# Will this change to a Trainium2 kernel pass its check?

The kernel runs 3 model parts in a row (fnetb, mingru, cerebras) on the 8 cores of one Trainium2 chip. It is written with Tile and Bass and kept as a source tree under src/, which a build step joins into one file. The check builds it, runs it in the instruction-level simulator with the race detector on, and compares the outputs with a reference. The source before the change passes.

## The change

~~~diff
--- a/src/cerebras/dense.py
+++ b/src/cerebras/dense.py
@@ -35,7 +35,7 @@
         for q in range(4):
             mm(q, f)
     wait(c.PE, c.act, counts[2])
-    for q in range(4):
+    for q in (2, 3, 1, 0):
         mm(q, 4)
         v = c.pe.by(mm(q, 5))
         eng, tick = ((c.ACT, c.act), (c.DVE, c.dve))[q % 2]
--- a/src/plan.py
+++ b/src/plan.py
@@ -20,8 +20,8 @@
     tables, up, down, gates, sides = fnetb.tables(ins), fnetb.up(ins), fnetb.down(ins), mingru.gates(ins), mingru.sides(ins)
     gated, gated_down, heads, dense = mingru.up(ins), mingru.down(ins), cerebras.heads(ins), cerebras.dense(ins)
     rows = [*tables, *small[:3], *up[:1], *small[3:7], *up[1:2], *small[7:11], *up[2:3], *small[11:16], *up[3:4], *small[16:], *up[4:]]
-    rows += [*keys(0, 2), *down, *keys(2, 7), *gates[:5], *early(0, 2), *gates[5:], *sides, *keys(7, 10), *early(2, 8)]
-    rows += [*gated, *keys(10, 13), *gated_down, *keys(13, 16), *later(8, 16), *heads[:6]]
-    rows += [*heads[6:], ("rows",), *dense]
+    rows += [*keys(0, 2), *down, *keys(2, 7), *gates, *sides[:3], *early(0, 2), *sides[3:], *keys(7, 10), *early(2, 8)]
+    rows += [("ends",), *gated, *keys(10, 13), *gated_down, *keys(13, 16), *heads[:7], ("shared2",), *later(8, 16)]
+    rows += [("rows",), *heads[7:], *dense]
     core.stream.list(rows)
 
--- a/src/schedule.py
+++ b/src/schedule.py
@@ -17,6 +17,7 @@
     plan.stream(c)
     c.turned, c.keys = [], Keys(c)
     gathers = [c.nc.dram_tensor(f"gather{i}", [1024, 768], BF) for i in (0, 1)]
+    c.marks = {"ends": (c.links.ends, 16), "shared2": (c.links.shared[2], 16)}
     with c.section("all layers"):
         fnet_layer(c)
         gates_part(c, gathers[0])
@@ -94,9 +95,9 @@
     carry.exchange(c, joined)
     c.stream.pump()
     prepared = trail.prepare(c, sided)
-    c.keys.flip("aaaaaaaa")
+    c.keys.flip("aaaaaaaaaaaa")
     counts = trail.trail(c, carry.combine(c, carry.receive(c)), prepared)
-    warm(c, 30)
+    warm(c, 10)
     c.stream.pump()
     product = lambda s: out.product(c, s, "go", 6, lambda f: (c.dve, counts[s, f]), "out_bias")
     sums.send(c, 2, product(1))
@@ -134,7 +135,7 @@
         c.keys.flip("ad"[c.keys.n % 2])
         c.stream.pump()
     normalized = intake.normalize(c, arrived)
-    warm(c, 40)
+    warm(c, 24)
     ready = intake.flip(c, normalized)
     warm(c, 12)
     q, k = heads.query_and_key(c, ready)
~~~

## Review

The diff adds c.marks in src/schedule.py and the rows ("ends",) and ("shared2",) in src/plan.py. Which lines of src/ read c.marks, the "rows" row, links.ends and links.shared, and where do the stream and key pumps live?

~~~text
$ grep -rnE 'marks|"rows"|\bends\b|shared|def (pump|list|flip|stream|warm|later|early|keys)\b|class (Stream|Keys)' src
src/schedule.py:123:    c.marks["rows"] = (c.pool, v)
src/common/sums.py:42:    c.links.to_pair(c.links.shared[e], c.links.lent, xt[:, 1], xt[:, 0])
src/common/sums.py:44:    return [ready, [c.links.shared[e].now]]
src/common/flip.py:11:def flip(core, xt, counts, gain, bias=None):
src/common/flip.py:12:    c, rows, ident = core, core.mem["rows"], core.mem["ident"]
src/common/norm.py:47:    c, st, rows = core, core.mem["stat" + of], core.mem["rows" + of]
src/common/warm.py:2:def warm(core, n, i=7):
src/common/core.py:24:        self.marks = {}
src/common/stream.py:16:class Stream:
src/common/stream.py:21:    def list(self, rows):
src/common/stream.py:34:    def pump(self):
src/common/stream.py:45:            if row[0] in c.marks:
src/common/stream.py:46:                wait(c.SP, *c.marks[row[0]])
src/common/stream.py:47:            return row[0] in c.marks
src/common/shared.py:4:    "send": ("act", 12288, (128, 768), BF), "rows": ("act", 13824, (128, 768), BF), "keep": ("act", 15360, (128, 768), BF),
src/common/columns.py:9:    def list(self, names):
src/common/exchange.py:15:        self.pair, self.shared = ([tick(f"{n}{e}") for e in range(4)] for n in ("pair", "shared"))
src/common/exchange.py:16:        self.ends, self.mix, self.x, self.parts = (tick(n) for n in ("ends_in", "mix_in", "x_in", "parts_in"))
src/fnetb/finish.py:27:        ins = c.ACT.activation(mem["rows"][:, at], mem["keep"][:, at], SQUARE, scale=768**-0.5, accum_out=total[:, h : h + 1])
src/fnetb/finish.py:32:    c.holds(c.act, *c.names("rows", "square_sums", "keep"))
src/plan.py:3:from src.common import columns, consts, shared
src/plan.py:9:    for table in (consts.PLAN, columns.PLAN, shared.PLAN, fnetb.TENSORS, mingru.TENSORS, cerebras.TENSORS):
src/plan.py:12:def stream(core):
src/plan.py:25:    rows += [*heads[6:], ("rows",), *dense]
src/mingru/gates.py:36:    return scan.ends(c)
src/mingru/scan.py:13:def ends(core):
src/mingru/carry.py:28:    c.links.gather(c.links.ends, mem["steps_t"][:], mem["step_t"][:])
src/mingru/carry.py:35:    wait(c.PE, *c.links.ends.now)
src/mingru/carry.py:57:    ends, _ = in_order(c, c.mem["last"], 12)
src/mingru/carry.py:59:    v = c.dve.by(V.tensor_tensor(second, entering, ends[:, 0:6], op=A.mult))
src/mingru/carry.py:61:    v = c.dve.by(V.tensor_tensor(second, second, ends[:, 6:12], op=A.add))
src/cerebras/intake.py:14:def flip(core, counts):
src/cerebras/widen.py:21:def flip(core, ready):
src/cerebras/plan.py:19:def keys(ins, first, last):
src/cerebras/keys.py:4:class Keys:
src/cerebras/keys.py:7:    def flip(self, engines):
~~~

That grep pointed to src/common/stream.py lines 16 to 47, where a row named in c.marks makes SP wait. How does pump admit a row, what stops it, and what guards the destination bytes of each load?

~~~text
$ cat -n src/common/stream.py | sed -n '1,75p'
1	from src.common.arena import REGION
2	from src.common.tick import Tick, wait, waits
3	UNIT, UNITS, SEMS, DEPTH = 1536, REGION["ring"][1] // 1536, 24, 6
4	RUN = 512
5	class Load:
6	    def __init__(self, name, source, shape, units, at):
7	        self.name, self.source, self.shape, self.units, self.at = name, source, shape, units, at
8	        self.tensor, self.landed, self.ready, self.freed = None, None, 0, None
9	    def pieces(self):
10	        out, source = self.tensor[:], self.source
11	        if 2 * self.shape[-1] < 2 * RUN:
12	            return [(out, source, None)]
13	        if len(self.shape) == 3:
14	            return [(out[:, i, :], source[:, i, :], RUN) for i in range(self.shape[1])]
15	        return [(out, source, RUN)]
16	class Stream:
17	    def __init__(self, core):
18	        self.core, self.landed = core, [Tick(core.tc, f"load{i}") for i in range(SEMS)]
19	        self.rows, self.loads, self.by_name, self.next, self.head, self.issued = [], [], {}, 0, 0, 0
20	        self.flying = []
21	    def list(self, rows):
22	        for row in rows:
23	            if callable(row) or len(row) != 4:
24	                self.rows.append(row)
25	                continue
26	            name, source, shape, units = row
27	            if self.head % UNITS + units > UNITS:
28	                self.head += UNITS - self.head % UNITS
29	            load = Load(name, source, shape, units, self.head)
30	            self.head += units
31	            self.rows.append(load)
32	            self.loads.append(load)
33	            self.by_name[name] = load
34	    def pump(self):
35	        while self.next < len(self.rows) and self.write(self.rows[self.next]):
36	            self.next += 1
37	    def write(self, row):
38	        c = self.core
39	        if isinstance(row, Load):
40	            return self.ring_load(row)
41	        if callable(row):
42	            row()
43	            return True
44	        if len(row) == 1:
45	            if row[0] in c.marks:
46	                wait(c.SP, *c.marks[row[0]])
47	            return row[0] in c.marks
48	        if row[4] not in c.free:
49	            return False
50	        self.hold()
51	        waits(c.SP, c.free[row[4]])
52	        tick = c.cached[len(self.flying) % len(c.cached)]
53	        self.flying.append((tick, tick.by(c.SP.dma_start(out=row[3], in_=row[1]), 16)))
54	        c.holds(tick, row[2])
55	        return True
56	    def hold(self):
57	        if len(self.flying) >= DEPTH:
58	            wait(self.core.SP, *self.flying[-DEPTH])
59	    def ring_load(self, load):
60	        c, i = self.core, self.issued
61	        over = [x for x in self.loads[:i] if x.at < load.at + load.units - UNITS and x.at + x.units > load.at - UNITS]
62	        if i >= SEMS:
63	            over.append(self.loads[i - SEMS])
64	        if any(x.freed is None for x in over):
65	            return False
66	        self.hold()
67	        load.tensor = c.mem.place(load.name, "ring", load.at % UNITS * UNIT, load.shape)
68	        for x in over:
69	            wait(c.SP, c.pe, x.freed)
70	        load.landed = self.landed[i % SEMS]
71	        for out, source, run in load.pieces():
72	            load.ready = load.landed.by(c.SP.dma_start(out=out, in_=source, max_dma_last_dim=run), 16)
73	        self.flying.append((load.landed, load.ready))
74	        c.holds(load.landed, load.tensor)
75	        self.issued += 1
~~~

Stream lines 3 to 75 show that a marked row makes SP wait, an unmarked row or an unfreed ring slot stops the pump, and DEPTH 6 bounds flying loads. The marks use links.ends and links.shared[2] at 16. What increments those two, and on which queues, in src/common/exchange.py?

~~~text
$ cat -n src/common/exchange.py | sed -n '1,75p'
1	from concourse.libnrt import PhysicalAddress
2	from concourse.replica_groups import get_dma_mask_from_physical, logical_to_physical_core_id
3	from src.common.tick import Tick, wait
4	ARMS = 128
5	def route(arm, rank):
6	    there = PhysicalAddress.from_phys(logical_to_physical_core_id(arm.logical - arm.logical % 8 + rank))
7	    return dict(pid=there.pnc, routing_id=there.rid, dma_engine_mask=get_dma_mask_from_physical(arm.pa.phys, there.phys))
8	def engines(to):
9	    return bin(to["dma_engine_mask"]).count("1")
10	class Links:
11	    def __init__(self, core):
12	        tick = lambda name: Tick(core.tc, name, fresh=True)
13	        self.core = core
14	        self.sent, self.lent, self.cast, self.read = (tick(n) for n in ("sent", "lent", "cast", "read"))
15	        self.pair, self.shared = ([tick(f"{n}{e}") for e in range(4)] for n in ("pair", "shared"))
16	        self.ends, self.mix, self.x, self.parts = (tick(n) for n in ("ends_in", "mix_in", "x_in", "parts_in"))
17	        self.rows, self.slices = tick("rows_in"), tick("slices_in")
18	        self.hello = tick("hello")
19	        self.root = [tick(f"root{i}") for i in range(3)]
20	        self.reads = dict.fromkeys(range(8), 0)
21	    def to_pair(self, arrived, read, theirs, mine):
22	        c = self.core
23	        for arm in c.POOL.switch_core_id(n=ARMS):
24	            c.POOL.remote_dma(theirs, mine, arrived.sem, read.sem, **route(arm, arm.logical % 8 ^ 1))
25	        arrived.arrives(16)
26	        read.arrives(16)
27	        return c.pool.by(c.POOL.nop())
28	    def gather(self, arrived, theirs, mine):
29	        self.broadcast(arrived, theirs, mine, repeat="R p f -> S p R f")
30	    def broadcast(self, arrived, theirs, mine, **pattern):
31	        c, G = self.core, self.core.POOL
32	        G.remote_dma_broadcast_einops(theirs, mine, arrived.sem, self.cast.sem, **pattern)
33	        self.cast.arrives(G.remote_dma_broadcast_local_sem_inc)
34	        arrived.arrives(16)
35	        wait(G, *self.cast.now)
36	        c.pool.by(G.nop())
37	    def arms(self, send, landed=None, settle=True):
38	        c, after = self.core, dict(self.reads)
39	        for arm in c.POOL.switch_core_id(n=ARMS):
40	            rank = arm.logical % 8
41	            sent = send(arm, rank)
42	            after[rank] = self.reads[rank] + sent
43	            if sent and settle:
44	                c.POOL.wait_ge(self.read.sem, after[rank])
45	            if landed:
46	                landed(rank)
47	        self.reads = after
48	        return c.pool.by(c.POOL.nop())
49	    def scatter(self, arrived, ranks, theirs, mine):
50	        send = lambda arm, rank: sum(self.transfer(arm, s, arrived, theirs[:, rank], mine(s)) for s in ranks)
51	        return self.arms(send, settle=False)
52	    def transfer(self, arm, rank, arrived, theirs, mine):
53	        to = route(arm, rank)
54	        self.core.POOL.remote_dma(theirs, mine, arrived.sem, self.read.sem, **to)
55	        return engines(to)
56	    def fan_out(self, arrived, theirs, mine):
57	        G, transfer = self.core.POOL, self.transfer
58	        send = lambda arm, rank: sum(transfer(arm, r, arrived, theirs, mine(r)) for r in range(8)) if rank == 0 else 0
59	        return self.arms(send, lambda rank: G.wait_ge(arrived.sem, 16 if rank < 4 else 8))
60	    def to_root(self, i, theirs, mine):
61	        G, arrived = self.core.POOL, self.root[i]
62	        send = lambda arm, rank: self.transfer(arm, 0, arrived, theirs(rank), mine)
63	        return self.arms(send, lambda rank: G.wait_ge(arrived.sem, 96) if rank == 0 else None)
64	    def greet(self):
65	        c, t = self.core, self.core.mem["hello"]
66	        v = c.dve.by(c.DVE.memset(t[:, 0:8], 0.0))
67	        wait(c.POOL, c.dve, v)
68	        send = lambda arm, rank: self.transfer(arm, rank ^ 1, self.hello, t[:, 8:16], t[:, 0:8])
69	        self.arms(send, lambda rank: c.POOL.wait_ge(self.hello.sem, 16))
70	        c.holds(c.dve, t)
71	        c.holds(c.pool, t)
~~~

The diff's third file is src/schedule.py, where the marks, the pumps, the key flips and the warm counts stand. In what program order do the pumps, key flips and exchanges come there up to gates_part?

~~~text
$ cat -n src/schedule.py | sed -n '10,89p'
10	from src.common.warm import warm
11	from src.fnetb import angles, columns, config as fnetb, down, finish, tables, tokens, up
12	from src.mingru import biases, carry, config as mingru, gates, out, sides, trail, up as gated
13	F = mybir.ActivationFunctionType
14	def run(tc, ins, outs):
15	    c = Core(tc, ins, outs)
16	    plan.place(c)
17	    plan.stream(c)
18	    c.turned, c.keys = [], Keys(c)
19	    gathers = [c.nc.dram_tensor(f"gather{i}", [1024, 768], BF) for i in (0, 1)]
20	    with c.section("all layers"):
21	        fnet_layer(c)
22	        gates_part(c, gathers[0])
23	        gated_part(c)
24	        attention(c, hand_over(c), gathers[1])
25	        dense_part(c, gathers)
26	    for out, gathered in zip(outs, gathers):
27	        stores.store(c, out[:, :], gathered[:, :])
28	    stores.store(c, outs[2][:, :], c.mem["all_y"][:].rearrange("p r d -> p (r d)"))
29	def fnet_layer(c):
30	    consts.load(c)
31	    tables.load(c)
32	    c.stream.pump()
33	    consts.build(c)
34	    c.rank = c.DVE.partition_id()
35	    warm(c, 36)
36	    c.links.greet()
37	    preload.prepare(c)
38	    angles.turn(c, 0)
39	    angles.turn(c, 1)
40	    for k in range(8):
41	        if k + 2 < 8:
42	            angles.turn(c, k + 2)
43	        tokens.add(c, k)
44	    ready = tokens.evacuate(c)
45	    sums.send(c, 0, columns.product(c, 1, ready))
46	    columns.product(c, 0, ready)
47	    c.columns.build()
48	    biases.build(c)
49	    preload.preload(c, F.Gelu_apprx_tanh)
50	    summed = sums.receive(c, 0)
51	    c.stream.pump()
52	    xt = c.mem["xt0"]
53	    ready = turn_over(c, 0, summed, fnetb.EPS, True, xt, fnetb.GAIN, fnetb.BIAS, flips="", idle=24)
54	    hid = up.up(c, xt, ready)
55	    c.stream.pump()
56	    sums.send(c, 1, down.product(c, 1, xt, hid))
57	    down.product(c, 0, xt, hid)
58	def turn_over(c, e, ready, eps, centred, xt, gain, bias=None, keep=None, flips="", idle=0):
59	    pieces = norm.halves(c)
60	    v = norm.stats(c, pieces, eps, centred, ready, keep)
61	    c.keys.flip(flips)
62	    warm(c, idle)
63	    flipped = flip(c, xt, norm.scale(c, pieces, centred, v), gain, bias)
64	    warm(c, 12)
65	    return sums.share(c, e, xt, flipped)
66	def gates_part(c, gather):
67	    mem = c.mem
68	    tables.spread_rows(c)
69	    summed = sums.receive(c, 1)
70	    c.stream.pump()
71	    c.keys.flip("aaaa")
72	    v = norm.stats(c, norm.halves(c), fnetb.EPS, True, summed)
73	    kept = finish.rows(c, v)
74	    c.keys.flip("aaaa")
75	    v = finish.mean_square(c, kept, mingru.EPS)
76	    pieces = [mem["keep"][:, 384 * h : 384 * h + 384] for h in (0, 1)]
77	    wait(c.ACT, c.dve, kept[1])
78	    c.keys.flip("aaa")
79	    warm(c, 20)
80	    scaled = norm.scale(c, pieces, False, v)
81	    flipped = flip(c, mem["xt1"], scaled, mingru.GAIN)
82	    warm(c, 12)
83	    ready = sums.share(c, 1, mem["xt1"], flipped)
84	    c.links.to_root(0, lambda r: gather[128 * r : 128 * r + 128, :], mem["keep"][:])
85	    c.holds(c.pool, mem["keep"], gather)
86	    c.holds(c.dve, mem["keep"])
87	    c.holds(c.act, mem["keep"])
88	    preload.preload(c, F.Sigmoid)
89	    waits(c.PE, ready[0])
~~~

The order up to gates_part is now printed: pumps stand at lines 32, 51, 55 and 70, and exchange.py lines 28 to 34 announce 16 arrivals per broadcast. Where do the later pumps, flips, exchanges and the "rows" mark of src/schedule.py stand?

~~~text
$ cat -n src/schedule.py | sed -n '89,168p'
89	    waits(c.PE, ready[0])
90	    begun = sides.begin(c, mem["xt1"])
91	    waits(c.PE, ready[1])
92	    joined = carry.join(c, gates.forget_and_feed(c, mem["xt1"], lambda f: None))
93	    sided = sides.end(c, mem["xt1"], begun)
94	    carry.exchange(c, joined)
95	    c.stream.pump()
96	    prepared = trail.prepare(c, sided)
97	    c.keys.flip("aaaaaaaa")
98	    counts = trail.trail(c, carry.combine(c, carry.receive(c)), prepared)
99	    warm(c, 30)
100	    c.stream.pump()
101	    product = lambda s: out.product(c, s, "go", 6, lambda f: (c.dve, counts[s, f]), "out_bias")
102	    sums.send(c, 2, product(1))
103	    product(0)
104	def gated_part(c):
105	    mem = c.mem
106	    c.keys.flip("aaaaaa")
107	    summed = sums.receive(c, 2)
108	    c.stream.pump()
109	    ready = turn_over(c, 2, summed, mingru.EPS, False, mem["xt0"], mingru.MLP_GAIN, keep=mem["keep"], flips="aaaa", idle=12)
110	    counts = gated.up(c, mem["xt0"], ready)
111	    c.stream.pump()
112	    product = lambda s: out.product(c, s, "md", 8, lambda f: (c.dve, counts[f // 2, s]))
113	    sums.send(c, 3, product(1))
114	    product(0)
115	def hand_over(c):
116	    summed = sums.receive(c, 3)
117	    a, d = sums.copy(c, 0, c.mem["keep"], [n for _, n in summed])
118	    wait(c.POOL, c.act, a)
119	    wait(c.POOL, c.dve, d)
120	    keep = c.mem["keep"]
121	    c.stream.pump()
122	    v = c.links.fan_out(c.links.rows, c.mem["row_in"][:], lambda r: keep[64 * (r % 2) : 64 * (r % 2) + 64, :])
123	    c.marks["rows"] = (c.pool, v)
124	    c.sliced = c.links.fan_out(c.links.slices, c.mem["x_slice"][:], lambda r: keep[:, 192 * (r % 4) : 192 * (r % 4) + 192])
125	    c.holds(c.pool, *c.names("keep", "row_in", "x_slice"))
126	    return v
127	def attention(c, arrived, gather):
128	    mem = c.mem
129	    prepare.build(c)
130	    c.links.to_root(1, lambda r: gather[128 * r : 128 * r + 128, :], mem["keep"][:])
131	    c.holds(c.pool, mem["keep"])
132	    c.stream.pump()
133	    while c.keys.n < BANKS:
134	        c.keys.flip("ad"[c.keys.n % 2])
135	        c.stream.pump()
136	    normalized = intake.normalize(c, arrived)
137	    warm(c, 40)
138	    ready = intake.flip(c, normalized)
139	    warm(c, 12)
140	    q, k = heads.query_and_key(c, ready)
141	    v = heads.value(c)
142	    preload.preload(c, F.Exp)
143	    multiplied = scores.multiply(c, q, k)
144	    scored = scores.cached(c, c.keys, q)
145	    new = scores.new(c, multiplied)
146	    c.stream.pump()
147	    d, a, spread = weights.rows(c, scored, new)
148	    mix.new(c, spread, v)
149	    mixed = mix.cached(c, weights.columns(c, d, a))
150	    preload.preload(c, F.Gelu_apprx_tanh)
151	    mix.exchange(c, mixed)
152	def dense_part(c, gathers):
153	    output.exchange(c, output.project(c))
154	    c.holds(c.pool, gathers[1])
155	    c.stream.pump()
156	    warm(c, 90)
157	    dense.down(c, dense.up(c, widen.flip(c, widen.normalize(c))))
158	    last.finish(c)
~~~

Pumps follow at lines 95, 100, 108, 111, 121, 132, 135, 146 and 155; the flips total is compared with BANKS at 133. The rows from keys, early and later come from src/cerebras/plan.py, which the first grep named. What destination, free key and ring units does each carry?

~~~text
$ cat -n src/cerebras/plan.py | sed -n '1,70p'
1	from src.common.arena import BF, F32
2	TENSORS = {
3	    "v_bias": ("const", 5440, (1, 384), BF), "o_bias": ("const", 6208, (1, 192), BF), "ones32": ("const", 6592, (128, 1), F32),
4	    "parity": ("const", 6624, (128, 192), BF),
5	    "flipped_keys": ("keys", 0, (128, 192, 128), BF), "values": ("values", 0, (128, 96, 256), BF),
6	    "row_in": ("act", 16896, (64, 768), BF), "rows_in": ("act", 23040, (64, 768), BF), "stat_in": ("act", 39584, (64, 8), F32),
7	    "raw_in": ("act", 39616, (64, 12), F32), "all_mix": ("act", 25728, (128, 8, 192), BF), "parts": ("act", 25728, (128, 8, 192), BF),
8	    "all_x": ("act", 6144, (128, 8, 102), F32), "x_sent": ("act", 29600, (128, 102), F32), "h_t": ("act", 3072, (128, 12, 64), BF), "q_t": ("act", 4608, (128, 192), BF),
9	    "k_t": ("act", 4992, (128, 192), BF), "qk": ("act", 5376, (128, 192), F32), "new_v": ("act", 24576, (64, 384), BF),
10	    "spread": ("act", 25344, (64, 3, 64), BF), "scores": ("act", 0, (128, 192), F32), "weights": ("act", 768, (64, 384), F32),
11	    "twice": ("act", 23040, (64, 3, 2, 128), BF), "weights_t": ("act", 37728, (128, 2, 192), BF), "mix_t": ("act", 38496, (128, 192), BF),
12	    "x_own": ("act", 28800, (128, 192), F32), "end_bias": ("act", 30368, (1, 192), BF),
13	    "x_slice": ("act", 30752, (128, 192), BF), "peak": ("act", 31136, (64, 16), F32), "y_own": ("act", 31200, (128, 192), BF),
14	    "wide_rows": ("act", 31584, (128, 1536), BF), "h2_t": ("act", 0, (128, 12, 128), BF), "hidden3": ("act", 3072, (128, 6, 128), BF),
15	    "partial": ("act", 34656, (128, 1536), BF), "all_y": ("act", 0, (128, 8, 192), BF),
16	}
17	def two_by_two(source):
18	    return source.rearrange("b h s e -> (b h s e)").rearrange("(q p x) -> p q x", p=128, x=256)
19	def keys(ins, first, last):
20	    source = two_by_two(ins["cerebras_k_past"])
21	    return [(f"key{i}", source[:, 6 * i : 6 * i + 6, :], (128, 6, 256), 2) for i in range(first, last)]
22	def values(ins, tensor, first, last, key):
23	    source = two_by_two(ins["cerebras_v_past"])
24	    return [(f"value{i}", source[:, 6 * i : 6 * i + 6, :], tensor, tensor[:, 6 * i : 6 * i + 6, :], key) for i in range(first, last)]
25	def heads(ins):
26	    fours = lambda name: ins[name].rearrange("(k c p) d -> k p c d", p=128, c=4)
27	    return [(f"c{n}{k}", fours(f"cerebras_w_{n}")[k], (128, 4, 384), 2) for n in "qkv" for k in range(3)]
28	def dense(ins):
29	    up = ins["cerebras_w_up"].rearrange("(k c p) d -> k p c d", p=128, c=2)
30	    down = ins["cerebras_w_down"].rearrange("(k p) d -> k p d", p=128)
31	    rows = [("co", ins["cerebras_w_o"].rearrange("(c p) d -> p c d", p=128), (128, 12, 192), 3)]
32	    return rows + [(f"cu{k}", up[k], (128, 2, 768), 2) for k in range(6)] + [(f"cd{k}", down[k], (128, 1536), 2) for k in range(6)]
~~~

The diff changes how many key flips stand before trail.trail, and the first grep placed the Keys class at src/cerebras/keys.py line 4. What does each flip wait for, which key tiles does it read or free, and which PSUM banks does it use?

~~~text
$ cat -n src/cerebras/keys.py | sed -n '1,60p'
1	from src.common import ring
2	from src.common.tick import wait
3	BANKS = 48
4	class Keys:
5	    def __init__(self, core):
6	        self.core, self.n = core, 0
7	    def flip(self, engines):
8	        c = self.core
9	        out = c.mem["flipped_keys"][:]
10	        for letter in engines:
11	            i, part = divmod(self.n, 3)
12	            w, at = c.stream.use(f"key{i}"), 4 + self.n % 4
13	            bank = ring.take(c, at)
14	            for q in (0, 1):
15	                for s in (0, 1):
16	                    to = bank[:, 256 * q : 256 * q + 256].rearrange("p (f s n) -> p s f n", f=2, s=2)[:, s]
17	                    lhsT = w[:, 2 * part + q, 128 * s : 128 * s + 128]
18	                    ins = c.PE.matmul(to, lhsT=lhsT, rhs=c.mem["ident"][:].rearrange("p (f n) -> p f n", f=2), start=True, stop=True)
19	            v = c.pe.by(ins)
20	            c.holds(c.pe, bank, c.mem["ident"], c.stream.by_name[f"key{i}"].tensor)
21	            if part == 2:
22	                c.stream.free(f"key{i}")
23	            eng, tick = (c.ACT, c.act) if letter == "a" else (c.DVE, c.dve)
24	            wait(eng, c.pe, v)
25	            piece = out[:, 4 * self.n : 4 * self.n + 4, :].rearrange("p f s -> p (f s)")
26	            tick.by(eng.copy(piece, bank[:]) if letter == "a" else eng.tensor_copy(piece, bank[:]))
27	            ring.done(c, at, tick)
28	            c.holds(tick, c.mem["flipped_keys"])
29	            self.n += 1
~~~

The diff reorders rows in src/plan.py, printed so far only at the lines the diff and grep show. What do early and later mean there, and where does plan.py read the rows from?

~~~text
$ cat -n src/plan.py | sed -n '1,40p'
1	from src.cerebras import config as cerebras_config
2	from src.cerebras import plan as cerebras
3	from src.common import columns, consts, shared
4	from src.fnetb import config as fnetb_config
5	from src.fnetb import plan as fnetb
6	from src.mingru import config as mingru_config
7	from src.mingru import plan as mingru
8	def place(core):
9	    for table in (consts.PLAN, columns.PLAN, shared.PLAN, fnetb.TENSORS, mingru.TENSORS, cerebras.TENSORS):
10	        core.mem.plan(table)
11	    core.columns.list(fnetb_config.COLUMNS + mingru_config.COLUMNS + cerebras_config.COLUMNS)
12	def stream(core):
13	    ins, values = core.ins, core.mem["values"]
14	    keys = lambda first, last: cerebras.keys(ins, first, last)
15	    early = lambda a, b: cerebras.values(ins, values, a, b, "values, first half")
16	    later = lambda a, b: cerebras.values(ins, values, a, b, "values, second half")
17	    vectors = (("gain_row", "fnetb_g_b0"), ("bias_row", "fnetb_b_b0"), ("down_bias", "fnetb_b_m0down"), ("out_bias", "mingru_b_o"))
18	    vectors += (("v_bias", "cerebras_b_v"), ("o_bias", "cerebras_b_o"), ("end_bias", "cerebras_b_down"))
19	    small = core.columns.loads() + [lambda v=v: consts.put(core, *v) for v in vectors]
20	    tables, up, down, gates, sides = fnetb.tables(ins), fnetb.up(ins), fnetb.down(ins), mingru.gates(ins), mingru.sides(ins)
21	    gated, gated_down, heads, dense = mingru.up(ins), mingru.down(ins), cerebras.heads(ins), cerebras.dense(ins)
22	    rows = [*tables, *small[:3], *up[:1], *small[3:7], *up[1:2], *small[7:11], *up[2:3], *small[11:16], *up[3:4], *small[16:], *up[4:]]
23	    rows += [*keys(0, 2), *down, *keys(2, 7), *gates[:5], *early(0, 2), *gates[5:], *sides, *keys(7, 10), *early(2, 8)]
24	    rows += [*gated, *keys(10, 13), *gated_down, *keys(13, 16), *later(8, 16), *heads[:6]]
25	    rows += [*heads[6:], ("rows",), *dense]
26	    core.stream.list(rows)
~~~

plan.py lines 23 to 25 beside the diff show unchanged ring-load order, so ring offsets stay. Flips move earlier (key10 by turn_over). Open: other tiles in regions keys and values, the free keys, c.cached reuse, PSUM banks, the two marks, dense order. Which tiles lie in those regions, and who sets c.free and c.cached?

~~~text
$ grep -rnE '\("(keys|values)", [0-9]|\.free\b|\.cached\b|values, (first|second)|"(ring|keys|values)": ?[\[(]|"partial"|def (use|free|take|done|arrives|by|wait|waits|now)\b' src
src/schedule.py:144:    scored = scores.cached(c, c.keys, q)
src/schedule.py:149:    mixed = mix.cached(c, weights.columns(c, d, a))
src/common/arena.py:3:REGION = {"const": (0, 7168), "keys": (7168, 49152), "values": (56320, 49152), "ring": (105472, 67584), "act": (173056, 39744)}
src/common/core.py:13:        self.cached = [Tick(tc, f"cached{i}") for i in range(6)]
src/common/core.py:20:        self.listed = [self.pe, self.act, self.dve, self.pool, self.first, self.small, self.late, *self.cached]
src/common/core.py:23:        self.free = {}
src/common/stream.py:48:        if row[4] not in c.free:
src/common/stream.py:51:        waits(c.SP, c.free[row[4]])
src/common/stream.py:52:        tick = c.cached[len(self.flying) % len(c.cached)]
src/common/stream.py:77:    def use(self, name):
src/common/stream.py:82:    def free(self, *names):
src/common/tick.py:5:    def by(self, ins, k=1):
src/common/tick.py:9:    def arrives(self, k):
src/common/tick.py:13:    def now(self):
src/common/tick.py:15:def wait(eng, tick, value):
src/common/tick.py:19:def waits(eng, pairs):
src/common/ring.py:2:def take(core, i):
src/common/ring.py:5:def done(core, i, tick):
src/fnetb/down.py:20:        c.stream.free(*(f"fdown{k}" for k in range(6)))
src/fnetb/tokens.py:29:    c.free["values, first half"] = [c.pe.now]
src/fnetb/plan.py:4:    "cos_t": ("values", 0, (128, 2, 1024), BF), "sin_t": ("values", 4096, (128, 2, 1024), BF), "x_cols": ("values", 8192, (128, 8, 384), BF),
src/fnetb/plan.py:5:    "angles": ("values", 14336, (128, 8, 512), BF), "x_rows": ("values", LATER, (128, 768), BF), "mixed": ("values", LATER + 3072, (128, 3, 512), BF),
src/fnetb/columns.py:17:        c.stream.free("cos_d", "sin_d")
src/fnetb/up.py:33:    c.stream.free(*(f"fup{k}" for k in range(6)))
src/plan.py:15:    early = lambda a, b: cerebras.values(ins, values, a, b, "values, first half")
src/plan.py:16:    later = lambda a, b: cerebras.values(ins, values, a, b, "values, second half")
src/mingru/gates.py:32:    c.stream.free(*(f"g{n}{k}" for n in "fu" for k in range(3)))
src/mingru/trail.py:23:    c.free["values, second half"] = [c.dve.now]
src/mingru/sides.py:25:    c.stream.free(*(f"gy{k}" for k in range(3)))
src/mingru/up.py:39:    c.stream.free(*(f"{n}{k}" for n in ("mg", "mu") for k in range(2)))
src/mingru/out.py:15:        c.stream.free(*(f"{name}{k}" for k in range(chunks // 2)))
src/cerebras/mix.py:12:    waits(c.PE, [t.now for t in c.cached])
src/cerebras/plan.py:5:    "flipped_keys": ("keys", 0, (128, 192, 128), BF), "values": ("values", 0, (128, 96, 256), BF),
src/cerebras/plan.py:15:    "partial": ("act", 34656, (128, 1536), BF), "all_y": ("act", 0, (128, 8, 192), BF),
src/cerebras/dense.py:23:    c.stream.free(*(f"cu{k}" for k in range(6)))
src/cerebras/dense.py:43:        out = mem["partial"][:, 384 * q : 384 * q + 384]
src/cerebras/dense.py:45:        c.holds(tick, mem["partial"], c.bank[q])
src/cerebras/dense.py:47:        c.links.scatter(c.links.parts, (2 * q, 2 * q + 1), mem["parts"], lambda s: mem["partial"][:, 192 * s : 192 * s + 192])
src/cerebras/dense.py:48:    c.stream.free(*(f"cd{k}" for k in range(6)))
src/cerebras/finish.py:17:    c.holds(c.pool, *c.names("partial", "y_own", "all_y"))
(44 lines in all)
~~~

core.py line 13 has six cached ticks, equal to DEPTH 6, so hold retires the former use of each. flipped_keys starts region keys; trail.py:23 frees the second half. Open: key7 at flip 21 needs a ring slot by line 95. What unit sizes do gates, sides and gated carry in src/mingru/plan.py (plan.py line 7)?

~~~text
$ cat -n src/mingru/plan.py | sed -n '1,60p'
1	from src.common.arena import BF, F32
2	LATER = 24576
3	TENSORS = {
4	    "state": ("values", LATER, (128, 6, 256), F32), "product": ("values", LATER + 6144, (128, 6, 256), F32),
5	    "decay": ("values", LATER + 12288, (128, 2, 256), F32), "drop": ("values", LATER + 14336, (128, 2, 256), F32),
6	    "feed": ("values", LATER + 16384, (128, 2, 256), F32), "side": ("values", LATER + 18432, (128, 6, 256), BF),
7	    "last": ("values", LATER + 22528, (128, 2, 12), F32),
8	    "step": ("values", LATER + 22624, (128, 12), F32), "carries": ("values", LATER + 23072, (128, 4, 12), F32),
9	    "carry": ("values", LATER + 23264, (128, 2, 6), F32), "step_t": ("act", 35680, (12, 128), F32), "steps_t": ("act", 31584, (12, 8, 128), F32), "opened": ("act", 3072, (128, 2, 512), BF),
10	    "forget_bias": ("const", 5376, (128, 12), F32), "out_bias": ("const", 3840, (1, 768), BF),
11	}
12	def pairs(ins, name):
13	    return ins[name].rearrange("(k c p) d -> k p c d", p=128, c=2)
14	def gates(ins):
15	    w = {n: pairs(ins, f"mingru_w_{n}") for n in "fu"}
16	    return [(f"g{n}{k}", w[n][k], (128, 2, 768), 2) for k in range(3) for n in "fu"]
17	def sides(ins):
18	    return [(f"g{n}{k}", pairs(ins, f"mingru_w_{n}")[k], (128, 2, 768), 2) for n in "yo" for k in range(3)]
19	def up(ins):
20	    w = {n: ins[f"mingru_w_m{m}"].rearrange("(k c p) d -> k p c d", p=128, c=3) for n, m in (("mg", "gate"), ("mu", "up"))}
21	    return [(f"{n}{k}", w[n][k], (128, 3, 1024), 4) for k in range(2) for n in ("mg", "mu")]
22	def down(ins):
23	    return [(f"md{k}", pairs(ins, "mingru_w_mdown")[k], (128, 2, 768), 2) for k in range(4)]
~~~

All gates and sides take 2 units, gated 4, md 2. From key3 to key7 lie 4*2+24=32 of 44 units, so key7 avoids unfreed key3; cv0 needs mu0 freed, putting the shared2 wait at pump 111. Open: the diff's q order in src/cerebras/dense.py. Which waits, ticks and scatters depend on that order?

~~~text
$ cat -n src/cerebras/dense.py | sed -n '1,52p'
1	from concourse import mybir
2	from src.common import ring
3	from src.common.tick import wait, waits
4	from src.cerebras.config import UP_BIAS
5	GELU = mybir.ActivationFunctionType.Gelu_apprx_tanh
6	def up(core, ready):
7	    c, mem, counts = core, core.mem, []
8	    w = [c.stream.use(f"cu{k}") for k in range(6)]
9	    waits(c.PE, ready)
10	    for n in range(3):
11	        bank = ring.take(c, 4 + n)
12	        for f in (0, 1):
13	            at = 128 * (2 * n + f)
14	            for k in range(12):
15	                lhsT = w[k // 2][:, k % 2, at : at + 128]
16	                ins = c.PE.matmul(bank[:, 128 * f : 128 * f + 128], lhsT=lhsT, rhs=mem["h2_t"][:, k, :], start=k == 0, stop=k == 11)
17	        wait(c.ACT, c.pe, c.pe.by(ins))
18	        for f in (0, 1):
19	            i = 2 * n + f
20	            ins = c.ACT.activation(mem["hidden3"][:, i, :], bank[:, 128 * f : 128 * f + 128], GELU, bias=c.columns.col(UP_BIAS, i), scale=1.0)
21	        counts.append(c.act.by(ins))
22	        ring.done(c, 4 + n, c.act)
23	    c.stream.free(*(f"cu{k}" for k in range(6)))
24	    c.holds(c.pe, mem["h2_t"], *c.bank[4:7])
25	    c.holds(c.act, mem["hidden3"], mem["cols"])
26	    return counts
27	def down(core, counts):
28	    c, mem = core, core.mem
29	    w = [c.stream.use(f"cd{k}") for k in range(6)]
30	    mm = lambda q, f: c.PE.matmul(
31	        c.bank[q][:, 0:384], lhsT=mem["hidden3"][:, f, :], rhs=w[f][:, 384 * q : 384 * q + 384], start=f == 0, stop=f == 5, skip_group_check=True
32	    )
33	    for f in range(4):
34	        wait(c.PE, c.act, counts[f // 2])
35	        for q in range(4):
36	            mm(q, f)
37	    wait(c.PE, c.act, counts[2])
38	    for q in range(4):
39	        mm(q, 4)
40	        v = c.pe.by(mm(q, 5))
41	        eng, tick = ((c.ACT, c.act), (c.DVE, c.dve))[q % 2]
42	        wait(eng, c.pe, v)
43	        out = mem["partial"][:, 384 * q : 384 * q + 384]
44	        v = tick.by(eng.tensor_copy(out, c.bank[q][:, 0:384]) if q % 2 else eng.copy(out, c.bank[q][:, 0:384]))
45	        c.holds(tick, mem["partial"], c.bank[q])
46	        wait(c.POOL, tick, v)
47	        c.links.scatter(c.links.parts, (2 * q, 2 * q + 1), mem["parts"], lambda s: mem["partial"][:, 192 * s : 192 * s + 192])
48	    c.stream.free(*(f"cd{k}" for k in range(6)))
49	    c.links.parts.arrives(96)
50	    c.holds(c.pe, mem["hidden3"], *c.bank[0:4])
~~~

dense.py lines 38 to 49 keep waits per q: the copy waits PE, POOL waits the copy, and 96 arrivals follow the loop; bank 0 now drains last instead of bank 3. The earlier grep named src/cerebras/finish.py line 17. Does finish.py reuse banks 0 to 3, partial or an overlapping tile on an assumption that q=3 is last?

~~~text
$ cat -n src/cerebras/finish.py | sed -n '1,40p'
1	from concourse import mybir
2	from src.common.tick import wait
3	A = mybir.AluOpType
4	def finish(core):
5	    c, mem, out = core, core.mem, core.bank[4][:, 0:192]
6	    wait(c.PE, *c.late.now)
7	    c.PE.matmul(out, lhsT=mem["ones"][:], rhs=mem["end_bias"][:], start=True, stop=False)
8	    wait(c.PE, *c.links.parts.now)
9	    for r in range(8):
10	        ins = c.PE.matmul(out, lhsT=mem["ident"][:], rhs=mem["parts"][:, r, :], start=False, stop=r == 7)
11	    wait(c.DVE, c.pe, c.pe.by(ins))
12	    v = c.dve.by(c.DVE.tensor_tensor(mem["y_own"][:], out, mem["x_own"][:], op=A.add))
13	    wait(c.POOL, c.dve, v)
14	    c.links.to_root(2, lambda r: mem["all_y"][:, r, :], mem["y_own"][:])
15	    c.holds(c.pe, *c.names("parts", "ident", "ones", "end_bias"), c.bank[4])
16	    c.holds(c.dve, *c.names("x_own", "y_own"), c.bank[4])
17	    c.holds(c.pool, *c.names("partial", "y_own", "all_y"))
~~~

finish.py lines 5 to 17 use bank 4 and wait for the full parts count, so no assumption on q=3 being last appears there. Cached ticks and the dense order close on printed lines; the bodies of Stream.use, ring.take, warm and trail stay unread. Does the changed kernel pass the check?

## Verdict

1. Ring-load order is unchanged, so offsets stay.
2. Weightiest risk: a flip needing an unissued key. After flips 11+12, n is 23, needing key7 at line 97. Key3 to key7 span 8+24=32 of 44 units (mingru/plan.py:16-18), so stream.py:61 avoids unfreed key3; SEMS 24 likely reaches key1, freed. Key10, needed at line 109 (n 29 to 32), reuses a gate slot; pump 100 follows the frees of key3 to key6.
3. Deadlock at marks: go2 likely waits for key0's release until pump 95, after carry.exchange, so the ends wait follows its send. cv0 reuses mu0, freed at mingru/up.py:39, so the shared2 wait comes at pump 111, after the share. The "rows" mark still waits for POOL's tick.
4. Semaphore race: exchange.py:25,34 announce 16 arrivals; six cached ticks (core.py:13) match DEPTH 6, so hold retires each former use.
5. Memory: early and later values still wait on c.free (tokens.py:29, trail.py:23).
6. Banks: four more flips keep n%4, so rotation stays; ring.take and trail's banks were unread, open but weighed low.
7. Dense: dense.py:42-47 waits per q; finish.py:8 waits for the total count and uses bank 4. Scatter order is free.

Forecast: passes.

## The check

~~~text
tile_stack_fnetb_mingru_cerebras.py: 53 modules, 1664 lines
Relative error of output 0 in the simulator: 3.646e-03
Relative error of output 1 in the simulator: 6.246e-03
Relative error of output 2 in the simulator: 7.384e-03
1 passed
~~~

## What the pass rests on

The changed kernel passed. The choice that weighs most is likely the ("shared2",) row standing behind key10 in SP's queue, since turn_over now flips key10 before sharing. What do Tick and wait in src/common/tick.py emit?

~~~text
$ cat -n src/common/tick.py | sed -n '1,30p'
1	class Tick:
2	    def __init__(self, tc, name, fresh=False):
3	        self.sem = tc.alloc_semaphore(name, fresh=fresh)
4	        self.name, self.n, self.base, self.seen = name, 0, 0, {}
5	    def by(self, ins, k=1):
6	        ins.then_inc(self.sem, k)
7	        self.n += k
8	        return self.n
9	    def arrives(self, k):
10	        self.n += k
11	        return self.n
12	    @property
13	    def now(self):
14	        return self, self.n
15	def wait(eng, tick, value):
16	    if value > max(tick.base, tick.seen.get(id(eng), 0)):
17	        eng.wait_ge(tick.sem, value - tick.base)
18	        tick.seen[id(eng)] = value
19	def waits(eng, pairs):
20	    for tick, value in pairs:
21	        wait(eng, tick, value)
~~~

The tick.py lines decide what a wait emits; stream.py was read to line 75, with use at line 77 and free at 82. Does use pump by itself, or only make PE wait for a load that is already issued?

~~~text
$ cat -n src/common/stream.py | sed -n '75,90p'
75	        self.issued += 1
76	        return True
77	    def use(self, name):
78	        load = self.by_name[name]
79	        assert load.tensor is not None, f"{name} has not been issued: its place is still taken"
80	        wait(self.core.PE, load.landed, load.ready)
81	        return load.tensor
82	    def free(self, *names):
83	        for name in names:
84	            load = self.by_name[name]
85	            load.freed = self.core.pe.n
86	            self.core.holds(self.core.pe, load.tensor)
~~~

The sharing side of shared[2] lies in src/common/sums.py, lines 42 to 44 of the first grep. Which ticks of the flipped halves does POOL wait for there before to_pair sends?

~~~text
$ cat -n src/common/sums.py | sed -n '30,46p'
30	def receive(core, e):
31	    c, counts, came = core, [], core.mem[f"recv{e}"]
32	    wait(c.PE, *c.links.pair[e].now)
33	    for h in (0, 1):
34	        ins = c.PE.matmul(c.bank[h][:, 0:384], lhsT=c.mem["ident"][:], rhs=came[:, 384 * h : 384 * h + 384], start=False, stop=True, skip_group_check=True)
35	        counts.append((c.pe, c.pe.by(ins)))
36	    c.holds(c.pe, came, c.mem["ident"], c.bank[0], c.bank[1])
37	    return counts
38	def share(core, e, xt, ready):
39	    c = core
40	    for tick, n in ready:
41	        wait(c.POOL, tick, n)
42	    c.links.to_pair(c.links.shared[e], c.links.lent, xt[:, 1], xt[:, 0])
43	    c.holds(c.pool, xt)
44	    return [ready, [c.links.shared[e].now]]
~~~

sums.py is the sending side of shared[2]; turn_over in src/schedule.py flips keys at line 61 before it calls flip from src/common/flip.py. Does that flip run on PE, behind the key matmuls, so that the share depends on them?

~~~text
$ cat -n src/common/flip.py | sed -n '1,45p'
1	from concourse import mybir
2	from src.common.tick import wait
3	A = mybir.AluOpType
4	IDENTITY = mybir.ActivationFunctionType.Identity
5	def gained(core, act, out, piece, gain, bias):
6	    if act:
7	        return core.ACT.activation(out, piece, IDENTITY, bias=bias if bias is not None else 0.0, scale=gain)
8	    if bias is None:
9	        return core.DVE.tensor_scalar(out, piece, gain, None, op0=A.mult)
10	    return core.DVE.tensor_scalar(out, piece, gain, bias, op0=A.mult, op1=A.add)
11	def flip(core, xt, counts, gain, bias=None):
12	    c, rows, ident = core, core.mem["rows"], core.mem["ident"]
13	    wait(c.PE, c.dve, counts[0])
14	    wait(c.PE, c.act, counts[1])
15	    flipped = []
16	    for h in (0, 1):
17	        for i in range(3):
18	            at = 128 * (3 * h + i)
19	            ins = c.PE.matmul(c.bank[h][:, 128 * i : 128 * i + 128], lhsT=rows[:, at : at + 128], rhs=ident[:], start=True, stop=True)
20	        flipped.append(c.pe.by(ins))
21	    c.holds(c.pe, rows, ident)
22	    for h, eng, tick in ((0, c.DVE, c.dve), (1, c.ACT, c.act)):
23	        wait(eng, c.pe, flipped[h])
24	        wait(eng, *c.links.lent.now)
25	        for i in range(3):
26	            j = 3 * h + i
27	            ins = gained(c, h, xt[:, 0, j, :], c.bank[h][:, 128 * i : 128 * i + 128], c.columns.col(gain, j), c.columns.col(bias, j) if bias else None)
28	        tick.by(ins)
29	        c.holds(tick, xt, c.bank[h], c.mem["cols"])
30	    return [c.dve.now, c.act.now]
~~~

flip.py lines 13 to 20 answer that the turn-over flip runs on PE after the key flips, and sums.py lines 40 to 42 make POOL wait for its results before sending. Does the changed kernel still finish when the ("shared2",) row stands ahead of key10 in SP's queue?

The ("shared2",) row stands behind key10 to key15 and cv0, so SP waits for shared[2] only after the keys that turn_over flips were loaded. Moved before keys(10, 13), pump 100 likely places the wait ahead of key10's load. At schedule.py line 61, PE then waits for key10, key10 waits behind SP's wait, and shared[2] waits for POOL, which waits for DVE and ACT copies of PE's later flip. Every core should stand in this cycle.

~~~diff
--- a/src/plan.py
+++ b/src/plan.py
@@ -21,7 +21,7 @@
     gated, gated_down, heads, dense = mingru.up(ins), mingru.down(ins), cerebras.heads(ins), cerebras.dense(ins)
     rows = [*tables, *small[:3], *up[:1], *small[3:7], *up[1:2], *small[7:11], *up[2:3], *small[11:16], *up[3:4], *small[16:], *up[4:]]
     rows += [*keys(0, 2), *down, *keys(2, 7), *gates, *sides[:3], *early(0, 2), *sides[3:], *keys(7, 10), *early(2, 8)]
-    rows += [("ends",), *gated, *keys(10, 13), *gated_down, *keys(13, 16), *heads[:7], ("shared2",), *later(8, 16)]
+    rows += [("ends",), *gated, ("shared2",), *keys(10, 13), *gated_down, *keys(13, 16), *heads[:7], *later(8, 16)]
     rows += [("rows",), *heads[7:], *dense]
     core.stream.list(rows)
 
~~~

A deadlock is likely: SP should wait for shared2 at 16 ahead of key10's load, and PE for that load. It likely shows in the run, with semaphores named.

~~~text
tile_stack_fnetb_mingru_cerebras.py: 53 modules, 1664 lines
E   concourse.bass_interp.DeadlockException: Deadlock detected!
Core 3 deadlocked waiting for Sem103 (dve), sem=106 is_ge 107 in I-3929
Core 3 deadlocked waiting for Sem153 (shared2), sem=0 is_ge 16 in I-3424
Core 3 deadlocked waiting for Sem135 (load16), sem=16 is_ge 32 in I-3859
Core 3 deadlocked waiting for Sem101 (pe), sem=85 is_ge 86 in I-3865
Core 3 deadlocked waiting for Sem101 (pe), sem=85 is_ge 89 in I-3907
(cores stuck: [0, 1, 2, 3, 4, 5, 6, 7]; every core's waits and its program are in check.log)
1 failed
~~~

## Why

In src/plan.py of the changed kernel the ("shared2",) row stands behind key10, and that version passed. At this row SP waits for shared2 (src/common/stream.py, lines 45 to 46). turn_over flips keys up to key10 on PE before the matmuls of src/common/flip.py, and POOL shares xt0 only after the copies of those matmuls.

With only this row moved ahead of keys(10, 13), the run deadlocked with all eight cores stuck; core 3 showed shared2 at 0 of 16 and load16, likely key10's semaphore, at 16 of 32. This bears out the row's position; the ring slots, the ("ends",) mark and the dense order were not isolated.

In these runs, an SP wait for another engine's progress held behind the loads which that progress needed, and failed ahead of one of them.

Read before the verdict: src/common/stream.py:1-75, src/common/exchange.py:1-75, src/schedule.py:10-89, src/schedule.py:89-168, src/cerebras/plan.py:1-70, src/cerebras/keys.py:1-60, src/plan.py:1-40, src/mingru/plan.py:1-60, src/cerebras/dense.py:1-52, src/cerebras/finish.py:1-40.
